# Will this change to a Trainium2 kernel pass its check?

The kernel runs 4 model parts in a row (falcon, t5enc, olmo, t5dec) on the 8 cores of one Trainium2 chip. It is written with Tile and Bass and kept as a source tree under src/, which a build step joins into one file. The check builds it, runs it in the instruction-level simulator with the race detector on, and compares the outputs with a reference. The source before the change passes.

## The change

~~~diff
--- a/src/common/columns.py
+++ b/src/common/columns.py
@@ -41,13 +41,6 @@
     scale = k.put("scale", [P, sums.shape[-1]], F32)
     norms.inverse_root(k, scale[:], sums[:], 1.0 / D, eps, slice(0, P))
     return scale
-def full_scale(k, x, bank, eps):
-    n = x.shape[-1]
-    sq = k.put("squared", [P, KT, n], BF)
-    k.act.activation(out=sq[:], in_=x, func=ACT.Square)
-    out = k.arena.bank(bank, [P, n], F32)
-    accumulate(k, out[:], [(k.consts.ones[:], sq[:, kt, :]) for kt in range(KT)])
-    return root(k, out, eps)
 def scaled(k, out, x, scale, parts=((0, 3), (3, 6), (11, 16), (6, 11))):
     for lo, hi in parts:
         engine = k.pool if hi == KT else k.dve
--- a/src/common/exchange.py
+++ b/src/common/exchange.py
@@ -1,12 +1,16 @@
 from contextlib import contextmanager
-from src.common.dims import BF, CORES, GROUP, KT, OWN, P, SHARE
+from src.common.dims import BF, CORES, GROUP, KT, OWN, P, PAIR, SHARE
+REPEAT = dict(repeat="R p f -> S p R f")
+STACK = dict(repeat="R p f -> S (R p) f")
 class Gathered:
-    def __init__(self, tile):
-        self.tile = tile
+    def __init__(self, tile, blocks=PAIR):
+        self.tile, self.count, self.part = tile, blocks, (tile[:], REPEAT)
+    def _view(self):
+        return self.tile[:].rearrange("p r (k j t) -> p r k j t", k=KT, t=SHARE)
     def moving(self, kt):
-        return self.tile[:].rearrange("p r (k j t) -> p r k j t", k=KT, t=SHARE)[:, :, kt].rearrange("p r j t -> p j r t")
+        return self._view()[:, :, kt].rearrange("p r j t -> p j r t")
     def blocks(self, j):
-        return self.tile[:].rearrange("p r (k j t) -> p r k j t", k=KT, t=SHARE)[:, :, :, j].rearrange("p r k t -> p k r t")
+        return self._view()[:, :, :, j].rearrange("p r k t -> p k r t")
 def travel(k, lane, moves, pattern):
     counted = not k.stage.startswith("d_")
     with k.tc.collective(replica_groups=GROUP, shared_outs=[dst for dst, _ in moves], sems=len(moves) + counted, stream=lane) as cc:
@@ -29,8 +33,6 @@
 OWNERS = dict(rearrange="R (S t) f -> S (R t) f", sizes={"t": SHARE})
 def scatter_rows(k, dst, src):
     travel(k, lane(k), [(dst, src)], OWNERS)
-REPEAT = dict(repeat="R p f -> S p R f")
-STACK = dict(repeat="R p f -> S (R p) f")
 @contextmanager
 def joint(k, parts, key="rows", apart=False):
     counted, n = not k.stage.startswith("d_"), len(parts)
--- a/src/common/plan.py
+++ b/src/common/plan.py
@@ -16,7 +16,7 @@
         offset += int(size * KB)
     return out
 def heads(when, size, offset):
-    return {name: at((offset + i * size * KB, size, when)) for i, name in enumerate(("qt", "kt", "v"))}
+    return {name: at((offset + int(i * size * KB), size, when)) for i, name in enumerate(("qt", "kt", "v"))}
 SPOTS = {
     "ident": always(CONST, 256),
     "sel": always(CONST + 256, 128),
--- a/src/common/publish.py
+++ b/src/common/publish.py
@@ -48,14 +48,17 @@
                     dst = out[block * P : (block + 1) * P, n * WIDE : (n + 1) * WIDE].rearrange("(r t) c -> r t c", t=SHARE)
                     k.sp.dma_start(out=dst, in_=every[:, i, at : at + SHARE, :])
     on_first(k, store)
-def activations(k, x, out, blocks):
+def activations(k, y, out, blocks):
     flips = k.ring(k.banks[-2:])
     for b in blocks:
-        row = k.put(f"orow{b}", [P, D], BF)
+        row, natural = k.put(f"orow{b}", [P, D], BF), k.put("nat", [P, KT, P], BF, skip=b * KT * P * 2)
+        for half in range(2):
+            tiles = slice(half * 8, half * 8 + 8)
+            k.copy(natural[:, tiles].rearrange("p k (r t) -> p k r t", r=CORES), y.blocks(b)[:, tiles])
         for half in range(2):
             flat = flips.next([P, KT // 2, P], BF)
             for i in range(KT // 2):
-                k.pe.transpose(out=flat[:, i, :], in_=x[:, half * 8 + i, b * P : (b + 1) * P], identity=k.consts.ident[:])
+                k.pe.transpose(out=flat[:, i, :], in_=natural[:, half * 8 + i, :], identity=k.consts.ident[:])
             k.copy(row[:, half * (D // 2) : (half + 1) * (D // 2)].rearrange("p (k c) -> p k c", c=P), flat[:])
         on_first(k, lambda: k.sp.dma_start(out=out[b * P : (b + 1) * P, :], in_=row[:]))
         yield busy(1.1)
--- a/src/olmo/layer.py
+++ b/src/olmo/layer.py
@@ -4,7 +4,7 @@
 from src.common.parts import OLMO
 from src.common.plan import HIGH
 from src.olmo import attn, mlp, qkv
-def main(k, x, before, vecs, late, later, memory):
+def main(k, x, before, vecs, late, later, memory, gain_next):
     k = k.at("o_in", HIGH, "main")
     xt = yield from as_is(k, x[OLMO.first], OLMO.first)
     k.quiet.remove("t5enc")
@@ -15,6 +15,6 @@
     x1t = yield from attn.steps(k.at("o_attn", HIGH), xt, heads, vecs["g_a2"])
     yield join(before.up)
     yield fork(Side(publish.rows(k, x, OLMO, k.outs[1], "y1_main"), True))
-    y = yield from mlp.steps(k.at("o_mlp", HIGH), x1t, vecs["g_m2"], before, late, later, memory)
+    y = yield from mlp.steps(k.at("o_mlp", HIGH), x1t, vecs["g_m2"], before, late, later, memory, gain_next)
     return y
 
--- a/src/olmo/mlp.py
+++ b/src/olmo/mlp.py
@@ -1,21 +1,24 @@
-from src.common import norms
-from src.common.chains import fork, until
-from src.common.dims import ACT, ALU, BF, CORES, KT, P
+from concourse import bass
+from src.common import flip, norms
+from src.common.chains import busy, fork, idle, until
+from src.common.dims import ACT, ALU, BF, CORES, D, F32, KT, OWN, P, SHARE, WIDE
+from src.common.exchange import Gathered, joint
 from src.common.glu import Glu
 from src.common.partial import keep_in
 from src.common.parts import OLMO
+from src.common.proj import accumulate
 from src.common.stream import Runs
 from src.olmo import config as c
-def steps(k, x1, gain, before, late, later, memory):
+def steps(k, x1, gain, before, late, later, memory, gain_next):
     total = before.x1
     weights = *(Runs(k.stream, f"olmo.{name}", c.RUN) for name in ("w_gate", "w_up")), None
-    normed = norms.Normed(k, total, OLMO, norms.rms_norm, c.EPS, gain, natural=True)
-    mlp = Glu(k, ACT.Silu, c.TILES, lambda q: x1, OLMO, "hid", keep_in(k, total), weights, normed.chains.get)
+    mlp = Glu(k, ACT.Silu, c.TILES, lambda q: x1, OLMO, "hid", keep_in(k, total), weights)
     used = lambda m: m % 2 and k.stream.done(f"olmo.w_gate{m // 2}", f"olmo.w_up{m // 2}")
     for i, step in enumerate(mlp.up(used)):
         yield step
         if i == 1:
             late(k)
+            own = own_tokens(k, x1)
     norms.warm(k)
     memory.start()
     yield fork(memory.chain)
@@ -24,14 +27,36 @@
     k.quiet.append("olmo")
     yield from mlp.down()
     k.stream.done("olmo.w_down")
-    yield until(normed.done(OLMO.first))
-    k.quiet.remove("olmo")
-    return added(k, x1.all(), normed.tiles[OLMO.first])
-def added(k, x1t, ht):
-    y = k.at("d_in").put("xt", [P, KT, c.TOKENS], BF)
-    natural = lambda t, b: t[:, :, b * P : (b + 1) * P].rearrange("p k (r t) -> p k r t", r=CORES)
-    for b in range(c.BLOCKS):
-        for engine, tiles in ((k.dve, slice(0, 12)), (k.pool, slice(12, KT))):
-            engine.tensor_tensor(out=natural(y, b)[:, tiles], in0=natural(x1t, b)[:, tiles], in1=ht.blocks(b)[:, tiles], op=ALU.add)
-    return y
+    there, q = k.at("d_in"), OLMO.first
+    h, y = Gathered(there.put("h", [P, CORES, KT * SHARE], BF), 1), Gathered(there.put("xt", [P, CORES, KT * OWN], BF))
+    with joint(k, [h.part, y.part]) as send:
+        k.quiet.remove("olmo")
+        yield until(mlp.rows.done)
+        xn = k.put("xn", [P, WIDE], BF, skip=q * WIDE * 2)
+        norms.rms_norm(k, total[q], xn, q, c.EPS)
+        yield idle(norms.NORM, True)
+        rows = flip.pair_to_channels(k, xn, q, gain, natural=True)
+        k.dve.tensor_tensor(out=rows[:], in0=rows[:], in1=own[:], op=ALU.add)
+        yield from send_normed(k, rows, gain_next, lambda src: send(0, src))
+        send(1, rows[:].rearrange("p k i -> p (k i)"))
+    yield idle(norms.GATHER - 1.0)
+    return h, y
+def own_tokens(k, x1):
+    own = k.put("last", [P, KT, OWN], BF)
+    view = x1.tile[:].rearrange("p r (m j s) -> p (r m) j s", m=2, s=P)
+    for j in range(c.BLOCKS):
+        k.act.dma_start(out=own[:, :, j * SHARE : (j + 1) * SHARE], in_=view[:, :, j, bass.ds(k.shared["me"] * SHARE, SHARE)], allow_slow_non_contiguous=True)
+    return own
+def send_normed(k, rows, gain, send):
+    x = rows[:, :, 0:SHARE]
+    sq, h, part = k.put("last", [P, KT, SHARE], BF, skip=1024), k.put("last", [P, KT, SHARE], BF, skip=1536), k.put("last", [P, KT, SHARE], F32, skip=2048)
+    k.act.activation(out=sq[:], in_=x, func=ACT.Square)
+    k.dve.tensor_tensor(out=part[:], in0=x, in1=gain[:].unsqueeze(2).to_broadcast([P, KT, SHARE]), op=ALU.mult)
+    yield idle(1.0, True)
+    sums, scale = k.arena.bank(k.banks[2], [P, SHARE], F32), k.put("stat", [P, SHARE], F32, skip=1344)
+    accumulate(k, sums[:], [(k.consts.ones[:], sq[:, kt, :]) for kt in range(KT)])
+    norms.inverse_root(k, scale[:], sums[:], 1.0 / D, c.EPS, slice(0, P))
+    k.dve.tensor_tensor(out=h[:], in0=part[:], in1=scale[:].unsqueeze(1).to_broadcast([P, KT, SHARE]), op=ALU.mult)
+    yield busy(0.5, True)
+    send(h[:].rearrange("p k t -> p (k t)"))
 
--- a/src/olmo/plan.py
+++ b/src/olmo/plan.py
@@ -20,7 +20,7 @@
     "x1own": at((QKV, 1, "o_out o_out")),
     "gate": at((WORK + 36 * KB, 4, "o_mlp o_mlp")),
     "hid": at((QKV, 4, "o_mlp o_mlp")),
-    "ht": at((HT + 8 * KB, 8, "o_mlp o_mlp")),
+    "last": at((QKV + 9 * KB, 3, "o_mlp o_mlp")),
 }
 ATTENTION = AttentionBanks((4, 5), (6,), 7, ())
 
--- a/src/schedule.py
+++ b/src/schedule.py
@@ -62,6 +62,6 @@
     normed, y, tail = yield from falcon.main(k, state, soon, in_qkv, in_falcon, entry)
     y, tail = yield from t5enc.main(k, normed, y, tail, flat, vecs["enc"], in_t5enc)
     kept = memory.Memory(k.at("d_in", LOW))
-    y = yield from olmo.main(k, y, tail, vecs["olmo"], in_olmo, in_decoder, kept)
-    yield from t5dec.main(k, y, vecs["dec"], kept.chain, lambda here, loads: send(here, "t5dec", loads))
+    h, y = yield from olmo.main(k, y, tail, vecs["olmo"], in_olmo, in_decoder, kept, vecs["dec"]["g_a"])
+    yield from t5dec.main(k, h, y, vecs["dec"], kept.chain, lambda here, loads: send(here, "t5dec", loads))
 
--- a/src/t5dec/attn.py
+++ b/src/t5dec/attn.py
@@ -1,24 +1,32 @@
+from concourse import bass
 from src.common import columns
 from src.common.attention import Attention
 from src.common.chains import busy, idle
-from src.common.dims import ALU, BF, F32, HEADS_DIM, KT, P
+from src.common.dims import ALU, BF, CORES, F32, HEADS_DIM, KT, P
 from src.common.exchange import joint
 from src.common.plan import HIGH
 from src.t5dec import config as c
 N = c.TOKENS
-def heads_of(k, name, h, spot, scale):
+def own_tiles(k, spot, y):
+    own = k.put(spot, [P, 2, N], BF)
+    view = y.blocks(0)[:, bass.ds(k.shared["me"] * 2, 2)]
+    for m in range(2):
+        k.act.dma_start(out=own[:, m, :].rearrange("p (r t) -> p r t", r=CORES), in_=view[:, m], allow_slow_non_contiguous=True)
+    return own
+def heads_of(k, name, moving, spot, scale):
     out, banks = k.put(spot, [P, 2, N], BF), k.ring()
     for m in range(2):
         psum = banks.next([P, N], F32)
-        cost = columns.project(k, k.stream.use("t5dec." + name), lambda kt: h[:, kt, :], psum[:], m)
+        cost = columns.project(k, k.stream.use("t5dec." + name), moving, psum[:], m)
         k.dve.tensor_scalar(out=out[:, m, :], in0=psum[:], scalar1=scale, scalar2=None, op0=ALU.mult)
         yield busy(cost)
     return out
-def values(k, h):
-    v, w, out = k.put("v", [P, 1, HEADS_DIM], BF), k.stream.use("t5dec.w_v"), k.ring(HIGH[2:]).next([P, HEADS_DIM], F32)
-    for kt in range(KT):
-        k.pe.matmul(out[:], lhsT=h[:, kt, :], rhs=w.part(kt, 0, HEADS_DIM), start=kt == 0, stop=kt == KT - 1)
-    k.copy(v[:, 0, :], out[:])
+def values(k, moving):
+    vt = yield from heads_of(k, "w_v", moving, "vt", 1.0)
+    v, flat = k.put("v", [P, 1, HEADS_DIM], BF), k.arena.bank(HIGH[3], [P, 2, P], BF)
+    for m in range(2):
+        k.pe.transpose(out=flat[:, m, :], in_=vt[:, m, :], identity=k.consts.ident[:])
+    k.copy(v[:, 0, :].rearrange("p (m t) -> p m t", m=2), flat[:])
     return v
 def attend(k, name, banks, q, keys, v, key_blocks, band, x, x1, gain, late=None):
     mixt, own = k.put("mixt", [P, 2, N], BF), k.put("own", [P, 2, N], BF)
--- a/src/t5dec/layer.py
+++ b/src/t5dec/layer.py
@@ -6,27 +6,19 @@
 from src.t5dec import attn, plan
 from src.t5dec import config as c
 N = c.TOKENS
-def main(k, y, vecs, memories, loads):
-    k = k.at("d_in", HIGH, "main")
-    x = y[:, :, 0:N]
-    x_own = columns.own_tiles(k, "own2", x)
-    h, gains = k.put("h", [P, KT, N], BF), vecs["g_a"][:].unsqueeze(2).to_broadcast([P, KT, N])
-    k.dve.tensor_tensor(out=h[:], in0=x, in1=gains, op=ALU.mult)
-    scale = columns.full_scale(k, x, HIGH[3], c.EPS)
-    yield busy(1.1)
-    columns.scaled(k, h, h, scale)
-    k = k.at("d_self", HIGH)
-    q = yield from attn.heads_of(k, "w_q", h, "qt", c.SCALE)
-    keys = yield from attn.heads_of(k, "w_k", h, "kt", 1.0)
-    v = attn.values(k, h)
-    yield busy(2.1)
+def main(k, h, y, vecs, memories, loads):
+    k = k.at("d_self", HIGH, "main")
+    x_own = attn.own_tiles(k, "own2", y)
+    q = yield from attn.heads_of(k, "w_q", h.moving, "qt", c.SCALE)
+    keys = yield from attn.heads_of(k, "w_k", h.moving, "kt", 1.0)
+    v = yield from attn.values(k, h.moving)
     k.stream.done("t5dec.w_q", "t5dec.w_k", "t5dec.w_v")
     x1 = k.put("own2", [P, 2, N], F32, skip=512)
     h = yield from attn.attend(k, "w_o", plan.ONE_BLOCK, q, keys, v, 1, lambda h, qb: k.consts.causal[:, P:], x_own, x1, vecs["g_c"])
     k.shared["y2"] = Side(publish.activations(k.at("d_cross", LOW), y, k.outs[2], range(2)))
     k.stream.done("t5dec.w_o")
     k = k.at("d_cross", HIGH)
-    q = yield from attn.heads_of(k, "w_cq", h, "qt", c.SCALE)
+    q = yield from attn.heads_of(k, "w_cq", lambda kt: h[:, kt, :], "qt", c.SCALE)
     k.stream.done("t5dec.w_cq")
     yield join(memories)
     loads(k, c.cross_loads(k.ins))
--- a/src/t5dec/plan.py
+++ b/src/t5dec/plan.py
@@ -9,7 +9,9 @@
     "mrow4": at((QKV + 12 * KB, 4, "d_in d_self")),
     "memt": at((WORK + 36 * KB, 4, "d_in d_self")),
     "mkey": at((WORK + 40 * KB, 1, "d_in d_self")),
-    **heads("d_self d_cross", 1, QKV + 9 * KB),
+    **heads("d_self d_cross", 0.5, QKV + 9 * KB),
+    "vt": at((QKV + 10 * KB + 512, 0.5, "d_self d_self")),
+    "nat": at((HT + 8 * KB, 8, "d_cross d_cross")),
     **{name: low + high for (name, low), high in zip(attention("d_self d_self", HT + 8 * KB, 128).items(), attention("d_cross d_cross").values())},
     "xt": at((HT + 24 * KB, 8, "d_in d_mlp")),
     "h": at((WORK + 24 * KB, 4, "d_in d_mlp")),
~~~

## Review

The diff halves the slots of heads in src/t5dec/plan.py, adds "vt" at QKV + 10 KB + 512 and "nat" at HT + 8 KB, and keeps "h" and "xt". This look, taken from that hunk, asks which other decoder tiles are placed over the bytes of "nat", "vt", "h" and "xt", and in which stages.

~~~text
$ cat -n src/t5dec/plan.py | sed -n '1,60p'
1	from src.common.plan import CROSS, HT, KB, QKV, ROWS, WORK, Y, AttentionBanks, at, attention, heads
2	SPOTS = {
3	    "kc": at((CROSS, 4, "d_in d_mlp")),
4	    "vc": at((CROSS + 4 * KB, 4, "d_in d_mlp")),
5	    "wkv": at((WORK + 8 * KB, 16, "d_in d_self")),
6	    "mrow": at((WORK, 8, "d_in d_self")),
7	    "mrow2": at((WORK + 28 * KB, 8, "d_in d_self")),
8	    "mrow3": at((HT + 16 * KB, 8, "d_in d_self")),
9	    "mrow4": at((QKV + 12 * KB, 4, "d_in d_self")),
10	    "memt": at((WORK + 36 * KB, 4, "d_in d_self")),
11	    "mkey": at((WORK + 40 * KB, 1, "d_in d_self")),
12	    **heads("d_self d_cross", 1, QKV + 9 * KB),
13	    **{name: low + high for (name, low), high in zip(attention("d_self d_self", HT + 8 * KB, 128).items(), attention("d_cross d_cross").values())},
14	    "xt": at((HT + 24 * KB, 8, "d_in d_mlp")),
15	    "h": at((WORK + 24 * KB, 4, "d_in d_mlp")),
16	    "mixf": at((HT, 4, "d_self d_cross")),
17	    "yf": at((HT + 4 * KB, 4, "d_self d_mlp")),
18	    "squared": at((ROWS + 8 * KB, 4, "d_in d_mlp")),
19	    "squares": at((ROWS + 12 * KB, 1, "d_in d_mlp")),
20	    "scale": at((ROWS + 13 * KB, 0.5, "d_in d_mlp")),
21	    "own": at((ROWS + 13 * KB + 512, 1, "d_in d_mlp")),
22	    "own2": at((ROWS + 14 * KB + 512, 1.5, "d_in d_mlp")),
23	    "orow": at((HT + 8 * KB, 4, "d_mlp d_mlp")),
24	    "orow0": at((HT + 16 * KB, 4, "d_cross d_cross")),
25	    "orow1": at((HT + 20 * KB, 4, "d_cross d_cross")),
26	    "gate": at((WORK + 36 * KB, 4, "d_mlp d_mlp")),
27	    "hid": at((QKV, 4, "d_mlp d_mlp")),
28	    "hidf": at((WORK, 12, "d_mlp d_mlp")),
29	    "wco": at((WORK + 28 * KB, 8, "d_cross d_cross")),
30	    "down0": at((WORK + 12 * KB, 8, "d_mlp d_mlp")),
31	    "down1": at((WORK + 28 * KB, 8, "d_mlp d_mlp")),
32	    "down2": at((HT + 12 * KB, 4, "d_mlp d_mlp")),
33	}
34	ONE_BLOCK = AttentionBanks((4, 5), (6,), 7, ())
35	MEMORY = AttentionBanks((4, 0), (6, 2), 7, ())
~~~

The lines show "mrow3" at HT + 16 KB until d_self, "orow" at HT + 8 KB and "down2" at HT + 12 KB in d_mlp, the last two over the new "nat". Line 13 also places the d_cross part of attention, with no offset written in these lines. This look, from the heads hunk, asks in src/common/plan.py what the offsets, the attention tiles and the stages are.

~~~text
$ cat -n src/common/plan.py | sed -n '1,80p'
1	KB = 1024
2	STAGES = (
3	    "start f_in f_qkv f_attn f_out f_mlp e_in e_qkv e_attn e_out e_mlp "
4	    "o_in o_qkv o_attn o_out o_mlp d_in d_self d_cross d_mlp"
5	).split()
6	CONST, ROWS, CROSS, HT, QKV, WORK, Y, STREAM, TOP = (n * KB for n in (0, 6, 26, 34, 66, 82, 123, 147, 207))
7	def at(*places):
8	    return [(offset, int(size * KB), *when.split()) for offset, size, when in places]
9	def always(offset, size):
10	    return [(offset, size, "start", "d_mlp")]
11	def attention(when, offset=WORK, keys=1024):
12	    sizes = {"s": keys // 128, "p": keys / 256, "pt": keys / 256, "mix": 1, "qpad": 2, "mixt": max(keys / 256, 0.5)}
13	    out = {}
14	    for name, size in sizes.items():
15	        out[name] = at((offset, size, when))
16	        offset += int(size * KB)
17	    return out
18	def heads(when, size, offset):
19	    return {name: at((offset + i * size * KB, size, when)) for i, name in enumerate(("qt", "kt", "v"))}
20	SPOTS = {
21	    "ident": always(CONST, 256),
22	    "sel": always(CONST + 256, 128),
23	    "norm": always(CONST + 384, 512),
24	    "pick": always(CONST + 2304, 128),
25	    "ones": always(CONST + 2432, 256),
26	    "causal": always(CONST + 2688, 512),
27	    "eps": always(CONST + 3200, 32),
28	    "vecs": always(CONST + 3232, 992),
29	    "onesf": always(CONST + 4224, 512),
30	    "stat": always(CONST + 4736, 1408),
31	    "x": at((ROWS, 8, "start d_mlp")),
32	    "xn": at((ROWS + 8 * KB, 4, "start o_mlp")),
33	    "hown": at((ROWS + 12 * KB, 4, "start o_mlp")),
34	    "yrow": at((ROWS + 16 * KB, 4, "start d_mlp")),
35	    "ysend": at((Y + 16 * KB, 8, "start d_mlp")),
36	    "ysend2": at((CROSS, 8, "start e_out")),
37	    "yrecv": at((Y, 16, "f_attn d_mlp")),
38	    "stream": always(STREAM, TOP - STREAM),
39	}
40	def merged(*tables):
41	    spots = {}
42	    for table in tables:
43	        for name, places in table.items():
44	            spots.setdefault(name, []).extend(places)
45	    order = {s: i for i, s in enumerate(STAGES)}
46	    live = [(name, o, o + n, order[a], order[b]) for name, places in spots.items() for o, n, a, b in places]
47	    for i, (name, lo, hi, a, b) in enumerate(live):
48	        assert lo % 32 == 0 and hi <= TOP and a <= b, name
49	        for other, lo2, hi2, a2, b2 in live[:i]:
50	            assert hi <= lo2 or hi2 <= lo or b < a2 or b2 < a, f"{name} and {other} share bytes"
51	    return spots
52	LOW, HIGH = (0, 1, 2, 3), (4, 5, 6, 7)
53	class AttentionBanks:
54	    def __init__(self, scores, probs, mix, proj):
55	        self.scores, self.probs, self.mix, self.proj = scores, probs, mix, proj
~~~

Attention in d_cross fills WORK to WORK + 23 KB and in d_self HT + 8 KB to HT + 13.5 KB, and for tiles that share bytes, merged (lines 46-50) goes by their declared stages. Open: byte reuse at "nat", "h", "last", order of collectives, "stat", banks. This look, from the layer hunk, asks when the y2 side holding "nat" is joined, relative to the d_mlp tiles.

~~~text
$ cat -n src/t5dec/layer.py | sed -n '1,70p'
1	from src.common import columns, norms, publish
2	from src.common.chains import Side, busy, fork, join
3	from src.common.dims import ACT, ALU, BF, F32, KT, P
4	from src.common.glu import WideGlu
5	from src.common.plan import HIGH, LOW
6	from src.t5dec import attn, plan
7	from src.t5dec import config as c
8	N = c.TOKENS
9	def main(k, y, vecs, memories, loads):
10	    k = k.at("d_in", HIGH, "main")
11	    x = y[:, :, 0:N]
12	    x_own = columns.own_tiles(k, "own2", x)
13	    h, gains = k.put("h", [P, KT, N], BF), vecs["g_a"][:].unsqueeze(2).to_broadcast([P, KT, N])
14	    k.dve.tensor_tensor(out=h[:], in0=x, in1=gains, op=ALU.mult)
15	    scale = columns.full_scale(k, x, HIGH[3], c.EPS)
16	    yield busy(1.1)
17	    columns.scaled(k, h, h, scale)
18	    k = k.at("d_self", HIGH)
19	    q = yield from attn.heads_of(k, "w_q", h, "qt", c.SCALE)
20	    keys = yield from attn.heads_of(k, "w_k", h, "kt", 1.0)
21	    v = attn.values(k, h)
22	    yield busy(2.1)
23	    k.stream.done("t5dec.w_q", "t5dec.w_k", "t5dec.w_v")
24	    x1 = k.put("own2", [P, 2, N], F32, skip=512)
25	    h = yield from attn.attend(k, "w_o", plan.ONE_BLOCK, q, keys, v, 1, lambda h, qb: k.consts.causal[:, P:], x_own, x1, vecs["g_c"])
26	    k.shared["y2"] = Side(publish.activations(k.at("d_cross", LOW), y, k.outs[2], range(2)))
27	    k.stream.done("t5dec.w_o")
28	    k = k.at("d_cross", HIGH)
29	    q = yield from attn.heads_of(k, "w_cq", h, "qt", c.SCALE)
30	    k.stream.done("t5dec.w_cq")
31	    yield join(memories)
32	    loads(k, c.cross_loads(k.ins))
33	    yield fork(k.shared["y2"])
34	    behind = lambda: loads(k.at("d_mlp"), c.late_loads(k.ins, (0, 2)))
35	    h = yield from attn.attend(k, "w_co", plan.MEMORY, q, k.shared["kc"], k.shared["vc"], c.MEMORY // P, None, x1, x1, vecs["g_m"], behind)
36	    norms.warm_gelu(k)
37	    k.stream.done("t5dec.w_co")
38	    loads(k.at("d_mlp"), c.late_loads(k.ins, (1,)))
39	    k = k.at("d_mlp", HIGH)
40	    use = k.stream.use
41	    w_down = lambda i, r, j: use(f"t5dec.w_down{i}").tiles[0][:, r, j, :]
42	    places = [("hidf", 0), ("hidf", 4096), ("hidf", 8192)]
43	    mlp = WideGlu(k, ACT.Gelu_apprx_tanh, c.TILES, h, use("t5dec.w_gate"), use("t5dec.w_up"), w_down, places)
44	    yield from mlp.up()
45	    outs = [k.arena.bank(bank, [P, N], F32) for bank in HIGH[:2]]
46	    yield from mlp.down([out[:] for out in outs], slice(0, N))
47	    own = k.put("own", [P, 2, N], BF)
48	    for m in range(2):
49	        k.dve.tensor_tensor(out=own[:, m, :], in0=outs[m][:], in1=x1[:, m, :], op=ALU.add)
50	    publish.own_columns(k, own, k.outs[3])
~~~

Line 33 forks y2 and line 34 loads late weights for d_mlp from inside the attend call of line 35; no join of y2 is on these lines. "nat" of block 1 starts at HT + 12 KB, the offset of "down2". This look asks where in t5dec attend the late callback fires and which yields stand before it.

~~~text
$ cat -n src/t5dec/attn.py | sed -n '1,60p'
1	from src.common import columns
2	from src.common.attention import Attention
3	from src.common.chains import busy, idle
4	from src.common.dims import ALU, BF, F32, HEADS_DIM, KT, P
5	from src.common.exchange import joint
6	from src.common.plan import HIGH
7	from src.t5dec import config as c
8	N = c.TOKENS
9	def heads_of(k, name, h, spot, scale):
10	    out, banks = k.put(spot, [P, 2, N], BF), k.ring()
11	    for m in range(2):
12	        psum = banks.next([P, N], F32)
13	        cost = columns.project(k, k.stream.use("t5dec." + name), lambda kt: h[:, kt, :], psum[:], m)
14	        k.dve.tensor_scalar(out=out[:, m, :], in0=psum[:], scalar1=scale, scalar2=None, op0=ALU.mult)
15	        yield busy(cost)
16	    return out
17	def values(k, h):
18	    v, w, out = k.put("v", [P, 1, HEADS_DIM], BF), k.stream.use("t5dec.w_v"), k.ring(HIGH[2:]).next([P, HEADS_DIM], F32)
19	    for kt in range(KT):
20	        k.pe.matmul(out[:], lhsT=h[:, kt, :], rhs=w.part(kt, 0, HEADS_DIM), start=kt == 0, stop=kt == KT - 1)
21	    k.copy(v[:, 0, :], out[:])
22	    return v
23	def attend(k, name, banks, q, keys, v, key_blocks, band, x, x1, gain, late=None):
24	    mixt, own = k.put("mixt", [P, 2, N], BF), k.put("own", [P, 2, N], BF)
25	    heads = Attention(k, banks, c.HEAD, lambda qb: q[:], [(keys, key_blocks * P)], lambda j: v[:, j, :], lambda qb: key_blocks, band, 1.0, lambda qb, flat: k.copy(mixt[:], flat), key_blocks * P)
26	    mixed, every, full = columns.Wide(k, "mixf", N), columns.Squares(k, N), columns.Wide(k, "yf", N)
27	    with joint(k, [mixed.part, full.part, every.part], "columns") as send:
28	        yield from heads.steps((0,))
29	        send(0, columns.flat(mixt[:]))
30	        if late:
31	            late()
32	        yield idle(columns.HALF)
33	        for m in range(2):
34	            out = k.arena.bank(HIGH[m], [P, N], F32)
35	            cost = columns.project(k, k.stream.use("t5dec." + name), mixed.moving, out[:], m)
36	            k.dve.tensor_tensor(out=x1[:, m, :], in0=out[:], in1=x[:, m, :], op=ALU.add)
37	            k.dve.tensor_scalar(out=own[:, m, :], in0=x1[:, m, :], scalar1=gain[:, m : m + 1], scalar2=None, op0=ALU.mult)
38	            yield busy(cost)
39	        send(1, columns.flat(own[:]))
40	        send(2, columns.own_squares(k, x1[:], HIGH[3]))
41	    yield idle(columns.HALF, True)
42	    scale = columns.spread_scale(k, every, HIGH[2], c.EPS)
43	    h = k.put("h", [P, KT, N], BF)
44	    columns.scaled(k, h, full.all(), scale)
45	    return h
~~~

The same layer lines name the side y2, the callback behind and late_loads. This look, from lines 26 to 38 of src/t5dec/layer.py, asks where over src/ the y2 side is finished and where late_loads, put, Side, fork and busy are defined.

~~~text
$ grep -rnE '"y2"|late_loads|cross_loads|down2|def put|class Side|def fork|def join|def busy|def idle|def until|def late|late\(|class Loads|def send|def bank|def joint|def own_tiles|def pair_to_channels' src
src/schedule.py:53:        send(here, "falcon", falcon_config.late_loads(ins), after)
src/schedule.py:58:        send(here, "olmo", olmo_config.late_loads(ins), k.shared["last section"])
src/common/flip.py:2:def pair_to_channels(k, xn, q, gain=None, bias=None, natural=False, bank=-1):
src/common/proj.py:12:def accumulate(k, out, pairs):
src/common/publish.py:23:def send(k, dst, moves, last=False):
src/common/arena.py:8:    def put(self, stage, spot, shape, dtype, skip=0):
src/common/arena.py:20:    def bank(self, bank, shape, dtype):
src/common/stream.py:46:    def send(self, k, loads, after=None):
src/common/columns.py:21:def own_tiles(k, spot, x):
src/common/columns.py:26:    accumulate(k, out, [(w.part(kt, m * P, (m + 1) * P), moving(kt)) for kt in range(KT)])
src/common/columns.py:33:    accumulate(k, out[:], [(k.consts.ones[:, 0:1], sq[:, m, :]) for m in range(2)])
src/common/columns.py:49:    accumulate(k, out[:], [(k.consts.ones[:], sq[:, kt, :]) for kt in range(KT)])
src/common/exchange.py:35:def joint(k, parts, key="rows", apart=False):
src/common/exchange.py:40:        def send(j, src):
src/common/chains.py:1:def busy(us, small=False):
src/common/chains.py:3:def idle(us, small=False):
src/common/chains.py:5:def until(test):
src/common/chains.py:7:def fork(side):
src/common/chains.py:9:def join(side):
src/common/chains.py:11:class Side:
src/common/chains.py:20:    def send(self, us):
src/common/kernel.py:25:    def put(self, spot, shape, dtype, skip=0):
src/t5dec/config.py:16:def cross_loads(ins):
src/t5dec/config.py:20:def late_loads(ins, runs):
src/t5dec/layer.py:26:    k.shared["y2"] = Side(publish.activations(k.at("d_cross", LOW), y, k.outs[2], range(2)))
src/t5dec/layer.py:32:    loads(k, c.cross_loads(k.ins))
src/t5dec/layer.py:33:    yield fork(k.shared["y2"])
src/t5dec/layer.py:34:    behind = lambda: loads(k.at("d_mlp"), c.late_loads(k.ins, (0, 2)))
src/t5dec/layer.py:38:    loads(k.at("d_mlp"), c.late_loads(k.ins, (1,)))
src/t5dec/attn.py:31:            late()
src/t5dec/plan.py:32:    "down2": at((HT + 12 * KB, 4, "d_mlp d_mlp")),
src/build.py:145:    def joined(self):
src/olmo/config.py:18:def late_loads(ins):
src/olmo/mlp.py:18:            late(k)
src/olmo/qkv.py:22:            proj.accumulate(k, out[:], [(xt[:, kt, b * P : (b + 1) * P], w.part(kt, 0, HEADS_DIM)) for kt in range(KT)])
src/falcon/config.py:16:def late_loads(ins):
src/falcon/mlp.py:21:                late(k)
src/t5enc/tail.py:21:    yield from s.tail_mlp.down(lambda q: always if q == ENC_TAIL.first else lambda: "y2" in k.shared and k.shared["y2"].done)
src/t5enc/layer.py:40:            late(k)
~~~

Late fires at line 31 of src/t5dec/attn.py, after the heads steps and send(0). The y2 side is waited on at src/t5enc/tail.py:21, and its "nat" puts come from its own yields. This look, from src/common/chains.py:1-20, asks how a forked side is interleaved with the main chain, which decides whether "nat" or "down2" is put first.

~~~text
$ cat -n src/common/chains.py | sed -n '1,80p'
1	def busy(us, small=False):
2	    return "busy", us, small
3	def idle(us, small=False):
4	    return "idle", us, small
5	def until(test):
6	    return "until", test, False
7	def fork(side):
8	    return "fork", side, False
9	def join(side):
10	    return "join", side, False
11	class Side:
12	    def __init__(self, steps, small=False):
13	        self.steps, self.small = steps, small
14	        self.ready, self.done, self.test, self.urgent = 0.0, False, always, False
15	def always():
16	    return True
17	class Wire:
18	    def __init__(self, driver):
19	        self.driver, self.free = driver, 0.0
20	    def send(self, us):
21	        self.free = max(self.free, self.driver.now) + us
22	        return self.free - self.driver.now
23	class Driver:
24	    def __init__(self):
25	        self.now, self.chains, self.lost = 0.0, [], 0.0
26	    def run(self, steps):
27	        self.chains.append(Side(steps))
28	        while live := [c for c in self.chains if not c.done]:
29	            live = [c for c in live if c.test()]
30	            ready = [c for c in live if c.ready <= self.now]
31	            if ready:
32	                self._advance(min(ready, key=lambda c: (not c.small, not c.urgent)))
33	            else:
34	                soonest = min(c.ready for c in live)
35	                self.lost, self.now = self.lost + soonest - self.now, soonest
36	    def _advance(self, chain):
37	        chain.test = always
38	        try:
39	            what, value, small = next(chain.steps)
40	        except StopIteration:
41	            chain.done = True
42	            return
43	        if what in ("busy", "idle"):
44	            chain.small = small
45	        if what == "busy":
46	            self.now += value
47	        elif what == "idle":
48	            chain.ready = self.now + value
49	        elif what == "until":
50	            chain.test = value
51	        elif what == "fork":
52	            value.ready = self.now
53	            self.chains.append(value)
54	        else:
55	            chain.test, value.urgent = (lambda: value.done), True
56	            if value not in self.chains:
57	                self.chains.append(value)
~~~

The driver picks a small, then an urgent, then the earliest listed ready chain (line 32); busy leaves main ready, so y2, appended at line 53, gets turns mainly while main is idle. Whether y2 runs before late() turns on the yields of Attention.steps. This look, from line 28 of src/t5dec/attn.py, asks which yields those are.

~~~text
$ cat -n src/common/attention.py | sed -n '1,80p'
1	from src.common.chains import busy
2	from src.common.dims import ACT, ALU, BANK, BF, F32, HEADS_DIM, P
3	from src.common.norms import FREE
4	HUGE = 3.0e38
5	class Softmax:
6	    def __init__(self, k, most):
7	        self.k = k
8	        self.scores, self.probs = k.slots("s", 4 * most, 2), k.slots("p", 2 * most, 2)
9	        self.low, self.total = k.slots("stat", 32, 8, 256), k.slots("stat", 32, 4, 512)
10	    def sums(self, heads):
11	        return self.total.next([P, heads], F32)
12	    def shifted(self, scores, keys, band, scale):
13	        s, low = self.scores.next([P, keys], F32), self.low.next([P, 1], F32)
14	        self.k.dve.tensor_tensor_reduce(out=s[:], in0=scores[:, 0:keys], in1=band, scale=-scale, scalar=HUGE, op0=ALU.add, op1=ALU.min, accum_out=low[:])
15	        return s[:], low, -1.0
16	    def plain(self, scores, keys):
17	        low = self.low.next([P, 1], F32)
18	        self.k.dve.reduce_max(out=low[:], in_=scores[:, 0:keys], axis=FREE, negate=True)
19	        return scores[:, 0:keys], low, 1.0
20	    def exponentials(self, s, low, sign, total):
21	        p = self.probs.next([P, s.shape[-1]], BF)
22	        self.k.act.activation(out=p[:], in_=s, func=ACT.Exp, bias=low[:], scale=sign, accum_out=total)
23	        return p
24	class Attention:
25	    def __init__(self, k, banks, e, queries, keys, values, key_blocks, band, scale, done, most=1024):
26	        self.k, self.e, self.queries, self.keys, self.values, self.key_blocks, self.band, self.scale, self.done = k, e, queries, keys, values, key_blocks, band, scale, done
27	        self.soft, self.heads = Softmax(k, most), HEADS_DIM // e
28	        self.scores, self.flips, self.mix_bank = k.ring(banks.scores), k.ring(banks.probs), banks.mix
29	        self.pts, self.mixes, self.inverses = k.slots("pt", 2 * most, 2), k.slots("mix", 512, 2), k.slots("stat", 32, 4, 640)
30	        self.shifts, self.probs, self.ready, self.total, self.out, self.mixed = {}, {}, {}, {}, {}, []
31	        self.pads, self.padded = [], {}
32	        if e < P:
33	            self.pads = [k.put("qpad", [P, self.heads, P], BF, skip=i * 1024) for i in range(2)]
34	            for pad in self.pads:
35	                k.dve.memset(pad[:], 0.0)
36	    def _pad(self, qb):
37	        if not self.pads:
38	            return
39	        pad, per = self.pads[len(self.padded) % 2], P // self.e
40	        self.padded[qb] = pad
41	        for s in range(per):
42	            rows = slice(s * self.e, (s + 1) * self.e)
43	            out = pad[:].rearrange("p (m s) t -> p m s t", s=per)[rows, :, s, :]
44	            self.k.dve.tensor_copy(out, self.queries(qb)[rows])
45	    def steps(self, blocks):
46	        work = [(qb, h) for qb in blocks for h in range(self.heads)]
47	        self._pad(work[0][0])
48	        for i in range(len(work) + 3):
49	            if i < len(work):
50	                self._score(*work[i])
51	            if 0 < i <= len(work):
52	                self._weigh(*work[i - 1])
53	            while self.mixed:
54	                self._hand_on(self.mixed.pop())
55	            if 1 < i <= len(work) + 1:
56	                self._flip(*work[i - 2])
57	            if i > 2:
58	                self._mix(*work[i - 3])
59	            if i + 1 < len(work) and work[i + 1][1] == 0:
60	                self._pad(work[i + 1][0])
61	            yield busy(0.3 + 0.25 * self.key_blocks(work[min(i, len(work) - 1)][0]))
62	        self._hand_on(self.mixed.pop())
63	    def _score(self, qb, h):
64	        k, e, n = self.k, self.e, self.key_blocks(qb)
65	        m, keys = h * e // P, n * P
66	        s, lhsT = self.scores.next([P, keys], F32), self.padded[qb][:, h, :] if self.pads else self.queries(qb)[:, m, :]
67	        at = 0
68	        for tile, count in self.keys:
69	            for lo in range(0, min(count, keys - at), BANK):
70	                hi = min(lo + BANK, count, keys - at)
71	                k.pe.matmul(s[:, at + lo : at + hi], lhsT=lhsT, rhs=tile[:, m, lo:hi], start=True, stop=True)
72	            at += count
73	        if h == 0:
74	            self.total[qb] = self.soft.sums(self.heads)
75	        self.shifts[qb, h] = self.soft.shifted(s, keys, self.band(h, qb), self.scale) if self.band else self.soft.plain(s, keys)
76	    def _weigh(self, qb, h):
77	        self.probs[qb, h] = self.soft.exponentials(*self.shifts.pop((qb, h)), self.total[qb][:, h : h + 1])
78	    def _flip(self, qb, h):
79	        k, p, n = self.k, self.probs.pop((qb, h)), self.key_blocks(qb)
80	        flat, pt = self.flips.next([P, n, P], BF), self.pts.next([P, n, P], BF)
~~~

Attention.steps yields busy alone (line 61), so y2, neither small nor urgent, likely gets no turn before late() at attn.py:31, and "nat" is put after "down2" if the load places its tile at once. This look, from the send listed at src/common/stream.py:46, asks when a load puts its tile.

~~~text
$ cat -n src/common/stream.py | sed -n '1,80p'
1	from concourse import mybir
2	from src.common import plan
3	from src.common.arena import size_of
4	from src.common.dims import BF, KT, P, QUADS
5	SHORT, LONG = 1024, 4096
6	UNIT = 8 * plan.KB
7	SEMS = 12
8	def burst(k, queue, sem, tiles, moves, most=SHORT, after=None):
9	    with k.tc.tile_critical(sync_engine=queue.engine, done={(sem, 16 * len(moves)): list(tiles)}) as section:
10	        for out, in_ in moves:
11	            queue.dma_start(out=out, in_=in_, max_dma_last_dim=most, allow_slow_non_contiguous=True).then_inc(sem, 16)
12	    if after is not None:
13	        sync = mybir.DependencyInfo(mybir.DependencyClass.Sync, mybir.DependencyReason.DATA)
14	        k.tc.add_manual_dep(section, after.name, sync, reason="a load that would hold up an exchange")
15	class Weight:
16	    def __init__(self, cut, per_unit):
17	        self.cut, self.per_unit, self.tiles = cut, per_unit, []
18	    def of(self, kt, lo):
19	        return self.tiles[kt // self.per_unit if self.cut == "tiles" else lo // self.per_unit]
20	    def part(self, kt, lo, hi):
21	        if self.cut == "tiles":
22	            return self.tiles[kt // self.per_unit][:, kt % self.per_unit, lo:hi]
23	        unit = lo // self.per_unit
24	        return self.tiles[unit][:, kt, lo - unit * self.per_unit : hi - unit * self.per_unit]
25	class Runs:
26	    def __init__(self, stream, name, width):
27	        self.run, self.width = (lambda i: stream.use(f"{name}{i}")), width
28	    def part(self, kt, lo, hi):
29	        return self.run(lo // self.width).part(kt, lo % self.width, lo % self.width + hi - lo)
30	    def of(self, kt, lo):
31	        return self.run(lo // self.width).of(kt, lo % self.width)
32	def runs(name, view, width):
33	    return [(f"{name}{i}", view[:, :, lo : lo + width]) for i, lo in enumerate(range(0, view.shape[2], width))]
34	class Unit:
35	    def __init__(self, key, k, source, spot, lo, hi, after):
36	        self.key, self.k, self.source, self.spot, self.lo, self.hi, self.after = key, k, source, spot, lo, hi, after
37	    def meets(self, other):
38	        return self.spot == other.spot and self.lo < other.hi and other.lo < self.hi
39	class Stream:
40	    def __init__(self, k, queue):
41	        self.k, self.queue = k, queue
42	        self.room = k.arena.spots["stream"][0][1]
43	        self.head, self.turn = 0, 0
44	        self.weights, self.missing, self.waiting, self.live = {}, {}, [], []
45	        self.sems = [k.tc.alloc_semaphore(f"stream{i}") for i in range(SEMS)]
46	    def send(self, k, loads, after=None):
47	        skips = {}
48	        for key, source, cut, spot in loads:
49	            if spot == "rewind":
50	                self.head, spot = 0, "stream"
51	            _, k_tiles, n = source.shape[0], source.shape[1], source.shape[-1]
52	            count, size = (k_tiles, n) if cut == "tiles" else (n, k_tiles)
53	            per_unit = count if len(source.shape) == 4 else min(count, UNIT // (size * size_of(BF)))
54	            self.weights[key] = Weight(cut, per_unit)
55	            for lo in range(0, count, per_unit):
56	                hi = min(lo + per_unit, count)
57	                view = source[:, lo:hi] if cut == "tiles" else source[:, :, lo:hi]
58	                place = spot(lo // per_unit) if callable(spot) else spot
59	                self.waiting.append(Unit(key, k, view, place, *self._bytes(view, place, skips), after))
60	                self.missing[key] = self.missing.get(key, 0) + 1
61	        self._pump()
62	    def _bytes(self, view, spot, skips):
63	        size = size_of(BF)
64	        for n in view.shape[1:]:
65	            size *= n
66	        if spot == "stream":
67	            if self.head + size > self.room:
68	                self.head = 0
69	            lo, self.head = self.head, self.head + size
70	        else:
71	            lo = skips.get(spot, 0)
72	            skips[spot] = lo + size
73	        return lo, lo + size
74	    def done(self, *keys):
75	        self.live = [u for u in self.live if u.key not in keys]
76	        self._pump()
77	    def _pump(self):
78	        stuck, waiting, self.waiting = False, self.waiting, []
79	        for unit in waiting:
80	            if unit.spot == "stream":
~~~

Send queues each unit and calls _pump at once (line 61); the rest of _pump from line 77 is not yet shown and stays open, as does which spots late_loads names. This look, from the put listed at src/common/arena.py:8, asks what a put over bytes still held does: refuse, wait, or release the earlier tile.

~~~text
$ cat -n src/common/arena.py | sed -n '1,60p'
1	from src.common import plan
2	class Arena:
3	    def __init__(self, sbuf, psum, spots):
4	        self.sbuf, self.psum, self.spots, self.count = sbuf, psum, spots, 0
5	    def _name(self, spot):
6	        self.count += 1
7	        return f"{spot}_{self.count}"
8	    def put(self, stage, spot, shape, dtype, skip=0):
9	        at = plan.STAGES.index(stage)
10	        for offset, size, a, b in self.spots[spot]:
11	            if plan.STAGES.index(a) <= at <= plan.STAGES.index(b):
12	                break
13	        else:
14	            raise ValueError(f"{spot} is not live in {stage}")
15	        columns = size_of(dtype)
16	        for n in shape[1:]:
17	            columns *= n
18	        assert skip + columns <= size, f"{spot}: {shape} at {skip} takes more than {size} bytes"
19	        return self.sbuf.tile(list(shape), dtype, name=self._name(spot), offset=offset + skip)
20	    def bank(self, bank, shape, dtype):
21	        return self.psum.tile(list(shape), dtype, name=self._name("bank"), offset=bank * 2 * plan.KB)
22	class Ring:
23	    def __init__(self, take, places):
24	        self.take, self.places, self.turn = take, places, 0
25	    def next(self, shape, dtype):
26	        place = self.places[self.turn % len(self.places)]
27	        self.turn += 1
28	        return self.take(place, shape, dtype)
29	def size_of(dtype):
30	    return {"float32": 4, "bfloat16": 2, "int32": 4}[str(dtype).split(".")[-1]]
~~~

Arena.put checks the stage and the size (lines 10-18) and passes an offset to sbuf.tile (line 19); over bytes still held it neither refuses nor releases, so Tile decides. Whether the down2 unit is placed at once is still open. This look, from _pump at src/common/stream.py:77 and late_loads at src/t5dec/config.py:20, asks how _pump places units, what spots the late loads carry, and where they are used.

~~~text
$ grep -rnE 'stuck|unit\.|u\.meets|self\.live|in runs|f"down|"down[0-9]|t5dec\.|"wco"|"nat"|def _place|def _load' src
src/main.py:4:from src.t5dec.config import SHARDS as T5DEC
src/schedule.py:66:    yield from t5dec.main(k, y, vecs["dec"], kept.chain, lambda here, loads: send(here, "t5dec", loads))
src/common/stream.py:44:        self.weights, self.missing, self.waiting, self.live = {}, {}, [], []
src/common/stream.py:75:        self.live = [u for u in self.live if u.key not in keys]
src/common/stream.py:78:        stuck, waiting, self.waiting = False, self.waiting, []
src/common/stream.py:80:            if unit.spot == "stream":
src/common/stream.py:81:                stuck = stuck or any(unit.meets(u) for u in self.live)
src/common/stream.py:82:            if stuck and unit.spot == "stream":
src/common/stream.py:87:        shape, source = list(unit.source.shape), unit.source
src/common/stream.py:88:        tile = unit.k.put(unit.spot, shape, BF, unit.lo)
src/common/stream.py:97:        self.load(tile, moves, SHORT, unit.after)
src/common/stream.py:98:        self.weights[unit.key].tiles.append(tile)
src/common/stream.py:99:        self.missing[unit.key] -= 1
src/common/stream.py:100:        self.live.append(unit)
src/t5dec/config.py:17:    yield "w_co", by_row(ins["t5dec_w_co"]), "tiles", "wco"
src/t5dec/config.py:22:    for i in runs:
src/t5dec/config.py:24:        yield key, source, cut, f"down{i}"
src/t5dec/layer.py:23:    k.stream.done("t5dec.w_q", "t5dec.w_k", "t5dec.w_v")
src/t5dec/layer.py:27:    k.stream.done("t5dec.w_o")
src/t5dec/layer.py:30:    k.stream.done("t5dec.w_cq")
src/t5dec/layer.py:37:    k.stream.done("t5dec.w_co")
src/t5dec/layer.py:41:    w_down = lambda i, r, j: use(f"t5dec.w_down{i}").tiles[0][:, r, j, :]
src/t5dec/layer.py:43:    mlp = WideGlu(k, ACT.Gelu_apprx_tanh, c.TILES, h, use("t5dec.w_gate"), use("t5dec.w_up"), w_down, places)
src/t5dec/attn.py:13:        cost = columns.project(k, k.stream.use("t5dec." + name), lambda kt: h[:, kt, :], psum[:], m)
src/t5dec/attn.py:18:    v, w, out = k.put("v", [P, 1, HEADS_DIM], BF), k.stream.use("t5dec.w_v"), k.ring(HIGH[2:]).next([P, HEADS_DIM], F32)
src/t5dec/attn.py:35:            cost = columns.project(k, k.stream.use("t5dec." + name), mixed.moving, out[:], m)
src/t5dec/plan.py:29:    "wco": at((WORK + 28 * KB, 8, "d_cross d_cross")),
src/t5dec/plan.py:30:    "down0": at((WORK + 12 * KB, 8, "d_mlp d_mlp")),
src/t5dec/plan.py:31:    "down1": at((WORK + 28 * KB, 8, "d_mlp d_mlp")),
src/t5dec/plan.py:32:    "down2": at((HT + 12 * KB, 4, "d_mlp d_mlp")),
src/t5dec/memory.py:22:    def _load(self):
~~~

Line 88 puts "down2" at once, since only "stream" units can be stuck (lines 81-82). So late() places it at HT + 12 KB before y2 puts "nat" of block 1 there, while mlp.down still has to read it. This look, from sbuf.tile at src/common/arena.py:19, asks in docs what Tile does with an earlier tile under an overlapping offset.

~~~text
$ grep -rnE 'overlap|releas|stale|evict|deadlock|offset=|same bytes|slot' docs
(library or docs, not printed)
~~~

These lines did not show the rule. This look, following src/common/arena.py:19, asks in lib/concourse/tile.py what happens to a tile whose bytes a later offset tile takes while reads of the former still follow.

~~~text
$ grep -rnE '(offset.*(tile|overlap|releas|wait|free|earlier))|overlap.*(tile|releas)|released tile|[Dd]eadlock.*(tile|releas|pool)|use.after|already released' lib/concourse/tile.py
(nothing)
~~~

The last lines did not show the rule for overlapping offsets, so the failure form is weighed, not closed. The lines read show "down2" placed at HT + 12 KB and used later. Open: "stat", "last", banks, collective order, and h and xt placed during o_mlp. What does the check give?

## Verdict

1. The change makes publish.activations copy y into "nat", at HT + 8 KB for 8 KB in d_cross. Block 1 has skip 1 * 16 * 128 * 2 = 4096, so it covers HT + 12 KB to HT + 16 KB. Before, the transposes read x directly and needed no such tile.
2. src/t5dec/plan.py:32 places "down2" on HT + 12 KB to HT + 16 KB in d_mlp. For tiles that share bytes, merged (src/common/plan.py:46-50) goes by their declared stages, and it accepts both.
3. layer.py:33 forks y2; line 34 loads down0 and down2 in late(), called at attn.py:31, inside d_cross. attention.py:61 yields busy alone, and chains.py:32 prefers the earlier listed chain on a tie, so y2 likely first runs at the idle of attn.py:32. stream.py:81-88 puts "down2" at once.
4. The second "nat" is therefore likely put after "down2", whose reads come later in mlp.down (layer.py:41-46). arena.py:19 only passes the offset and releases nothing.
5. The new tile then likely waits for the release of "down2", while the down matmuls likely stand behind the y2 transposes on k.pe: a cycle. The rule of Tile was not seen, so a bad read remains possible.
6. Head tiles of 0.5 KB fit: 128 * 2 * 2 = 512 bytes. Collective order, "stat", "last", banks and h and xt during o_mlp remain open, with lower weight.

Forecast: deadlock.

## The check

~~~text
tile_stack_falcon_t5_olmo_t5dec_b.py: 51 modules, 1960 lines
E   concourse.bass_interp.DeadlockException: Deadlock detected!
E   Tile down1_1229_10464 (needed by I-14091, InstRemoteWaitInc from src/common/stream.py:9) is waiting for a slot of tag 'offset=112640 bytes=8192 bufs=1 align_bytes=32' of pool 'arena' (bufs=1); all of that tag's slots are held by wco_1161_9890.
E   Tile nat_1206_10262 (needed by I-10263, InstTensorCopy from src/common/kernel.py:42) is waiting for a slot of tag 'offset=47104 bytes=4096 bufs=1 align_bytes=32' of pool 'arena' (bufs=1); all of that tag's slots are held by down2_1200_10215.
E   If the tiles on a line above must be live at the same time, raise bufs= for their tag or give some of them another tag.
E   If tiles on the same bytes must be live at the same time, give one of them other bytes, for example with offset= or a larger ring window.
Core 0 deadlocked waiting for tile slot down1_1229_10464 (space=SB, bytes=1048576, tag=Some("offset=112640 bytes=8192 bufs=1 align_bytes=32_arena_95")) in I-14091
Core 0 deadlocked waiting for tile slot nat_1206_10262 (space=SB, bytes=524288, tag=Some("offset=47104 bytes=4096 bufs=1 align_bytes=32_arena_95")) in I-10263
Core 0 deadlocked waiting for tile slot nat_1206_10262 (space=SB, bytes=524288, tag=Some("offset=47104 bytes=4096 bufs=1 align_bytes=32_arena_95")) in I-10264
(cores stuck: [0]; every core's waits and its program are in check.log)
1 failed
~~~

## Finding the cause

The check confirms the deadlock: the nat tile at offset 47104, which is HT + 12 KB, waits for down2, and down1 waits for wco. HT + 8 KB to HT + 12 KB carries only "orow" in d_mlp. This look, from the plan of src/t5dec, asks which tiles lie at QKV or HT in the late stages, to find 4 KB for the second block.

~~~text
$ grep -rnE '\((QKV|HT)\b|"orow|orow\{|d_cross|d_mlp' src
src/common/publish.py:54:        row, natural = k.put(f"orow{b}", [P, D], BF), k.put("nat", [P, KT, P], BF, skip=b * KT * P * 2)
src/common/publish.py:70:    row = k.put("orow", [P, CORES, HEADS_DIM], BF)
src/common/plan.py:4:    "o_in o_qkv o_attn o_out o_mlp d_in d_self d_cross d_mlp"
src/common/plan.py:10:    return [(offset, size, "start", "d_mlp")]
src/common/plan.py:31:    "x": at((ROWS, 8, "start d_mlp")),
src/common/plan.py:34:    "yrow": at((ROWS + 16 * KB, 4, "start d_mlp")),
src/common/plan.py:35:    "ysend": at((Y + 16 * KB, 8, "start d_mlp")),
src/common/plan.py:37:    "yrecv": at((Y, 16, "f_attn d_mlp")),
src/t5dec/layer.py:18:    k.shared["y2"] = Side(publish.activations(k.at("d_cross", LOW), y, k.outs[2], range(2)))
src/t5dec/layer.py:20:    k = k.at("d_cross", HIGH)
src/t5dec/layer.py:26:    behind = lambda: loads(k.at("d_mlp"), c.late_loads(k.ins, (0, 2)))
src/t5dec/layer.py:30:    loads(k.at("d_mlp"), c.late_loads(k.ins, (1,)))
src/t5dec/layer.py:31:    k = k.at("d_mlp", HIGH)
src/t5dec/plan.py:3:    "kc": at((CROSS, 4, "d_in d_mlp")),
src/t5dec/plan.py:4:    "vc": at((CROSS + 4 * KB, 4, "d_in d_mlp")),
src/t5dec/plan.py:8:    "mrow3": at((HT + 16 * KB, 8, "d_in d_self")),
src/t5dec/plan.py:9:    "mrow4": at((QKV + 12 * KB, 4, "d_in d_self")),
src/t5dec/plan.py:12:    **heads("d_self d_cross", 0.5, QKV + 9 * KB),
src/t5dec/plan.py:13:    "vt": at((QKV + 10 * KB + 512, 0.5, "d_self d_self")),
src/t5dec/plan.py:14:    "nat": at((HT + 8 * KB, 8, "d_cross d_cross")),
src/t5dec/plan.py:15:    **{name: low + high for (name, low), high in zip(attention("d_self d_self", HT + 8 * KB, 128).items(), attention("d_cross d_cross").values())},
src/t5dec/plan.py:16:    "xt": at((HT + 24 * KB, 8, "d_in d_mlp")),
src/t5dec/plan.py:17:    "h": at((WORK + 24 * KB, 4, "d_in d_mlp")),
src/t5dec/plan.py:18:    "mixf": at((HT, 4, "d_self d_cross")),
src/t5dec/plan.py:19:    "yf": at((HT + 4 * KB, 4, "d_self d_mlp")),
src/t5dec/plan.py:20:    "squared": at((ROWS + 8 * KB, 4, "d_in d_mlp")),
src/t5dec/plan.py:21:    "squares": at((ROWS + 12 * KB, 1, "d_in d_mlp")),
src/t5dec/plan.py:22:    "scale": at((ROWS + 13 * KB, 0.5, "d_in d_mlp")),
src/t5dec/plan.py:23:    "own": at((ROWS + 13 * KB + 512, 1, "d_in d_mlp")),
src/t5dec/plan.py:24:    "own2": at((ROWS + 14 * KB + 512, 1.5, "d_in d_mlp")),
src/t5dec/plan.py:25:    "orow": at((HT + 8 * KB, 4, "d_mlp d_mlp")),
src/t5dec/plan.py:26:    "orow0": at((HT + 16 * KB, 4, "d_cross d_cross")),
src/t5dec/plan.py:27:    "orow1": at((HT + 20 * KB, 4, "d_cross d_cross")),
src/t5dec/plan.py:28:    "gate": at((WORK + 36 * KB, 4, "d_mlp d_mlp")),
src/t5dec/plan.py:29:    "hid": at((QKV, 4, "d_mlp d_mlp")),
src/t5dec/plan.py:30:    "hidf": at((WORK, 12, "d_mlp d_mlp")),
src/t5dec/plan.py:31:    "wco": at((WORK + 28 * KB, 8, "d_cross d_cross")),
src/t5dec/plan.py:32:    "down0": at((WORK + 12 * KB, 8, "d_mlp d_mlp")),
src/t5dec/plan.py:33:    "down1": at((WORK + 28 * KB, 8, "d_mlp d_mlp")),
src/t5dec/plan.py:34:    "down2": at((HT + 12 * KB, 4, "d_mlp d_mlp")),
(62 lines in all)
~~~

Inside t5dec, QKV + 12 KB to QKV + 16 KB carries only "mrow4", until d_self, in these lines, but src/t5enc/tail.py:21 waits for y2, so tiles of that tail may be live in the decoder. This look, from that line, asks which tiles and stages the tail holds until y2 is done.

~~~text
$ cat -n src/t5enc/tail.py | sed -n '1,50p'
1	from src.common import norms, publish
2	from src.common.chains import Side, always, fork
3	from src.common.parts import ENC_TAIL, Part
4	from src.common.plan import LOW
5	from src.t5enc import mlp
6	from src.t5enc import config as c
7	class Tail:
8	    def __init__(self, k, s):
9	        self.x1 = s.x1
10	        self.normed = norms.Normed(k.at("e_out", LOW, "tail"), s.x1, ENC_TAIL, norms.rms_norm, c.EPS, s.vecs["g_m"], None, "ht2")
11	        self.down = Side(down(k, s))
12	        self.up = Side(up(k, s, self.normed, self.down))
13	def up(k, s, normed, then):
14	    k = k.at("e_mlp", LOW, "tail")
15	    there = k.at("e_mlp", LOW, "publish")
16	    out = lambda q: Side(publish.rows(there, s.y, Part(q, q + 1), k.outs[1], f"y1_{q}"), True)
17	    s.tail_mlp = mlp.units(k, s, normed, "hid2", out)
18	    yield from s.tail_mlp.up(lambda m: k.stream.done(f"t5enc.w_gate{m}", f"t5enc.w_up{m}"))
19	    yield fork(then)
20	def down(k, s):
21	    yield from s.tail_mlp.down(lambda q: always if q == ENC_TAIL.first else lambda: "y2" in k.shared and k.shared["y2"].done)
22	    k.stream.done("t5enc.w_down")
~~~

The tail waits for y2.done before its last down, so "hid2" (line 17) may still be held while the decoder runs in d_cross. Its bytes decide where "nat" may go. This look, from that name, asks in src/t5enc/plan.py where "hid2", "ht2" and the other tail tiles are placed.

~~~text
$ cat -n src/t5enc/plan.py | sed -n '1,60p'
1	from src.common.plan import HT, KB, QKV, WORK, AttentionBanks, at, attention, heads
2	SPOTS = {
3	    "early": at((WORK, 24, "f_mlp e_qkv")),
4	    **heads("e_qkv e_out", 4, QKV),
5	    "vt": at((QKV + 12 * KB, 4, "e_qkv e_qkv")),
6	    **attention("e_attn e_out"),
7	    "band": at((WORK + 24 * KB, 12, "e_qkv e_out")),
8	    "ht": at((HT, 8, "e_out o_qkv")),
9	    "ht2": at((HT + 8 * KB, 16, "e_out o_out")),
10	    "hid": at((QKV, 4, "e_mlp e_mlp")),
11	    "hid2": at((QKV + 4 * KB, 5, "e_mlp d_mlp")),
12	    "gate": at((WORK + 36 * KB, 4, "e_mlp o_out")),
13	}
14	ATTENTION = AttentionBanks((0, 2), (4, 5), 6, (7,))
~~~

src/t5enc/plan.py:11 puts "hid2" at QKV + 4 KB for 5 KB until d_mlp, so it ends at QKV + 9 KB; the head tiles end at QKV + 10.5 KB, and "mrow4" at QKV + 12 KB ends in d_self before memories is joined. HT + 8 KB stays clear of down2. Does moving the second block to QKV + 12 KB let the build finish?

The message names the nat tile at offset 47104, which is HT + 12 KB, waiting for the slot held by down2. The change put an 8 KB "nat" at HT + 8 KB, so block 1 covers the bytes of "down2". layer.py forks y2 and then enters attend, whose late() at once loads down2 through Stream._pump. Main yields busy alone up to there, so the y2 side likely puts its second "nat" only at the next idle, after down2. That tile waits for the down matmuls to release down2, while they likely stand behind the transposes of y2. down1 waits for wco, likely for the same reason. The placement line of "nat" in src/t5dec/plan.py set it off.

~~~diff
--- a/src/common/publish.py
+++ b/src/common/publish.py
@@ -51,7 +51,7 @@
 def activations(k, y, out, blocks):
     flips = k.ring(k.banks[-2:])
     for b in blocks:
-        row, natural = k.put(f"orow{b}", [P, D], BF), k.put("nat", [P, KT, P], BF, skip=b * KT * P * 2)
+        row, natural = k.put(f"orow{b}", [P, D], BF), k.put(f"nat{b}", [P, KT, P], BF)
         for half in range(2):
             tiles = slice(half * 8, half * 8 + 8)
             k.copy(natural[:, tiles].rearrange("p k (r t) -> p k r t", r=CORES), y.blocks(b)[:, tiles])
--- a/src/t5dec/plan.py
+++ b/src/t5dec/plan.py
@@ -11,7 +11,8 @@
     "mkey": at((WORK + 40 * KB, 1, "d_in d_self")),
     **heads("d_self d_cross", 0.5, QKV + 9 * KB),
     "vt": at((QKV + 10 * KB + 512, 0.5, "d_self d_self")),
-    "nat": at((HT + 8 * KB, 8, "d_cross d_cross")),
+    "nat0": at((HT + 8 * KB, 4, "d_cross d_cross")),
+    "nat1": at((QKV + 12 * KB, 4, "d_cross d_cross")),
     **{name: low + high for (name, low), high in zip(attention("d_self d_self", HT + 8 * KB, 128).items(), attention("d_cross d_cross").values())},
     "xt": at((HT + 24 * KB, 8, "d_in d_mlp")),
     "h": at((WORK + 24 * KB, 4, "d_in d_mlp")),
~~~

The build likely finishes, since neither nat tile shares bytes with down0, down1, down2 or hid2 any more. The run then likely passes; the collective order and the bytes of "last", "h" and "xt" were not checked in full and remain the larger risk.

~~~text
tile_stack_falcon_t5_olmo_t5dec_b.py: 51 modules, 1961 lines
Relative error of output 0 in the simulator: 5.224e-03
Relative error of output 1 in the simulator: 6.657e-03
Relative error of output 2 in the simulator: 7.689e-03
Relative error of output 3 in the simulator: 8.649e-03
1 passed
~~~

The fix was run again with one part left out at a time (lines of the changed kernel):
- src/common/publish.py:54: needed; without it: E   KeyError: 'nat'
- src/t5dec/plan.py:14: needed; without it: E   KeyError: 'nat0'

## Why

The change has publish.activations copy y into "nat", 8 KB at HT + 8 KB, so its second block lies on the 4 KB of "down2" at HT + 12 KB. In src/t5dec/layer.py y2 is forked before the attend call whose late() loads down2, which mlp.down reads later. The numbers in down2_1200 and nat_1206 show that down2 was put first. Tile's scheduler stopped at the build with nat waiting for the slot held by down2. The runs do not isolate which engine order closes the cycle. With block 0 kept at HT + 8 KB and block 1 moved to QKV + 12 KB, the check passed.

In these runs, a y2 tile on the bytes of the early-loaded down2 deadlocked despite disjoint declared stages, while y2 tiles clear of those bytes held.

Read before the verdict: src/t5dec/plan.py:1-60, src/common/plan.py:1-80, src/t5dec/layer.py:1-70, src/t5dec/attn.py:1-60, src/common/chains.py:1-80, src/common/attention.py:1-80, src/common/stream.py:1-80, src/common/arena.py:1-60.
